# Will this change to a Trainium2 kernel pass its check?

The kernel runs 3 model parts in a row (opt350, modernb, gemma1b) on the 8 cores of one Trainium2 chip. It is written with Tile and Bass and kept as a source tree under src/, which a build step joins into one file. The check builds it, runs it in the instruction-level simulator with the race detector on, and compares the outputs with a reference. The source before the change passes.

## The change

~~~diff
--- a/src/common/arena.py
+++ b/src/common/arena.py
@@ -17,7 +17,7 @@
 class Arena:
     def __init__(self, nc):
         self.nc = nc
-        self.placed = {}
+        self.placed, self.bytes, self.exposed = {}, {}, []
         self.duos = [nc.alloc_psum_tensor(f"duo{i}", [128, 1024], F32) for i in range(4)]
     def place(self, name, span, at, shape, dtype=BF):
         first, room = SPANS[span]
@@ -27,7 +27,15 @@
         assert at % 32 == 0 and at + size <= room, (name, at, size, room)
         t = self.nc.alloc_sbuf_tensor_at(name, list(shape), dtype, offset=first + at)
         self.placed[name] = t
+        self.bytes[t.name] = (first + at, first + at + size)
         return t
+    def expose(self, *tensors):
+        self.exposed += [self.bytes[t.name] for t in tensors]
+    def private(self, t):
+        if t.name not in self.bytes:
+            return True
+        lo, hi = self.bytes[t.name]
+        return all(hi <= a or b <= lo for a, b in self.exposed)
     def tensors(self):
         return [*self.placed.values(), *self.duos]
 
--- a/src/common/section.py
+++ b/src/common/section.py
@@ -8,7 +8,10 @@
     def close(self, tensors):
         self.closer.eng.wait_ge(*self.closer.last()).then_inc(self.cx.fin, 1)
         self.count += 1
-        self.done[(self.cx.fin, self.count)] = [t[:] for t in tensors]
+        return self.set(self.count, tensors)
+    def set(self, count, tensors):
+        self.done[(self.cx.fin, count)] = [t[:] for t in tensors]
+        return count
     def free(self, marks, *tensors):
         self.closer.see(*marks)
         self.close(tensors)
@@ -19,12 +22,15 @@
     before = {i.name for i in nc.all_instructions()}
     state = Open(cx, closer)
     with cx.tc.tile_critical(name=name, done=state.done):
+        entered = state.close([])
         yield state
         for lane in cx.lanes:
             if lane is not closer and lane.n:
                 closer.see(lane.last())
         seen = names_in(i for i in nc.all_instructions() if i.name not in before)
         early = {ap.tensor.name for aps in state.done.values() for ap in aps}
-        state.close([t for t in cx.mem.tensors() if t.name in seen - early])
+        late = [t for t in cx.mem.tensors() if t.name in seen - early]
+        state.set(entered, [t for t in late if cx.mem.private(t)])
+        state.close([t for t in late if not cx.mem.private(t)])
     cx.in_order()
 
--- a/src/gemma1b/plan.py
+++ b/src/gemma1b/plan.py
@@ -68,6 +68,7 @@
     t.y2T = small("y2T", [128, KT, TOK], bf)
     t.y2 = small("y2", [TOK, D], bf)
     assert at <= 26176, at
+    m.expose(t.rows, t.x2, t.x2all, t.part_out, t.parts, t.y2)
     return t
 def cache(cx, name, s, tile):
     return (tile, cx.ins[f"gemma1b_{name}_past"][s, 0, :, :].rearrange("(p b) e -> p b e", b=BLK))
--- a/src/modernb/plan.py
+++ b/src/modernb/plan.py
@@ -56,6 +56,7 @@
     t.y1T = m.place("m_y1T", "act", 2560, [128, KT, 16])
     t.rows = m.place("m_rows", "act", 29728, [16, D])
     t.yT = m.place("m_yT", "act", 29152, [128, KT, OWN])
+    m.expose(*t.kv, t.first, t.last, t.mine, t.rows, t.y1)
     return t
 def rows(cx, t, names):
     return {n: (getattr(t, n)[:], cx.ins[f"modernb_w_{n[1:]}"][:, :].rearrange("(j p) n -> p j n", p=128)) for n in names}
--- a/src/opt350/plan.py
+++ b/src/opt350/plan.py
@@ -39,6 +39,7 @@
     t.part_in = [[m.place(f"o_part_in{h}{d}", "act", 23552 + 768 * (3 * h + d), [128, 4, OWN]) for d in range(3)]
                  for h in (0, 1)]
     t.tmp = m.place("o_tmp", "act", 3584, [OWN, D], F32)
+    m.expose(t.mixT, t.heads, t.x1T, t.x1P, t.y0, *t.part_out[0], *t.part_out[1], *t.part_in[0], *t.part_in[1])
     return t
 def qkv_loads(cx, t):
     ins = cx.ins
--- a/src/schedule.py
+++ b/src/schedule.py
@@ -26,6 +26,7 @@
     t, m, g = opt_plan.place(cx), modernb_plan.place(cx), gemma_plan.place(cx)
     y0_in = cx.mem.place("y0_in", "west", 0, [96, 7, 1024])
     y1_in = cx.mem.place("y1_in", "west", 0, [48, 7, 768])
+    cx.mem.expose(y0_in, y1_in)
     acc = cx.duos[3]
     flat = lambda x: x[:, :, :].rearrange("p a c -> p (a c)")
     with exchange.alltoall(cx, t.heads[:], t.mixT[:], "R p (S c) -> S p R c"):
~~~

## Review

The change marks some tensors as exposed; tensors of a section that share no byte with an exposed one, and that body.free has not already released, are released at the section's entry instead of its end. First question: how do Open, close, free and the section body in src/common/section.py use the done dictionary before the change?

~~~text
$ cat -n src/common/section.py | sed -n '1,60p'
1	from contextlib import contextmanager
2	def names_in(instructions):
3	    aps = [getattr(a, "bass_ap", None) for i in instructions for a in (*i.ins, *i.outs)]
4	    return {ap.tensor.name for ap in aps if ap is not None}
5	class Open:
6	    def __init__(self, cx, closer):
7	        self.cx, self.closer, self.done, self.count = cx, closer, {}, 0
8	    def close(self, tensors):
9	        self.closer.eng.wait_ge(*self.closer.last()).then_inc(self.cx.fin, 1)
10	        self.count += 1
11	        self.done[(self.cx.fin, self.count)] = [t[:] for t in tensors]
12	    def free(self, marks, *tensors):
13	        self.closer.see(*marks)
14	        self.close(tensors)
15	@contextmanager
16	def section(cx, name, closer=None):
17	    nc, closer = cx.nc, closer or cx.pool
18	    cx.in_order()
19	    before = {i.name for i in nc.all_instructions()}
20	    state = Open(cx, closer)
21	    with cx.tc.tile_critical(name=name, done=state.done):
22	        yield state
23	        for lane in cx.lanes:
24	            if lane is not closer and lane.n:
25	                closer.see(lane.last())
26	        seen = names_in(i for i in nc.all_instructions() if i.name not in before)
27	        early = {ap.tensor.name for aps in state.done.values() for ap in aps}
28	        state.close([t for t in cx.mem.tensors() if t.name in seen - early])
29	    cx.in_order()
~~~

Lines 8 to 11 show one wait and one increment of cx.fin per close, with the count starting at 0 in each section, and lines 26 to 28 release the section's tensors last. Who else in src/ uses fin, section, free or in_order?

~~~text
$ grep -rnE '\bfin\b|section\(|\.free\(|in_order|def see|def last|tile_critical|closer' src
src/opt350/layer.py:34:    with section(cx, "opt350_project"):
src/opt350/layer.py:44:    with section(cx, "opt350_up_own", cx.sp):
src/opt350/layer.py:48:    with section(cx, "opt350_peers") as body:
src/opt350/layer.py:53:        body.free([t.up_free], t.wup)
src/opt350/layer.py:55:    with section(cx, "opt350_peers_rest"):
src/opt350/layer.py:59:    with section(cx, "opt350_down_own") as body:
src/opt350/layer.py:64:        body.free([t.down_free], t.wdown)
src/gemma1b/layer.py:18:    with section(cx, "gemma1b_projections"):
src/gemma1b/layer.py:22:    with section(cx, "gemma1b_keys0", cx.sp):
src/gemma1b/layer.py:25:    with section(cx, "gemma1b_loads"):
src/gemma1b/layer.py:34:    with section(cx, "gemma1b_keys1"):
src/gemma1b/layer.py:39:    with section(cx, "gemma1b_attention"):
src/gemma1b/layer.py:55:    with section(cx, "gemma1b_mlp"):
src/gemma1b/layer.py:61:def last(cx, g):
src/gemma1b/layer.py:62:    with section(cx, "gemma1b_finish"):
src/modernb/layer.py:18:    with section(cx, "modernb_constants", cx.sp):
src/modernb/layer.py:25:    with section(cx, "modernb_slots"):
src/modernb/layer.py:30:    with section(cx, "modernb_keys"):
src/modernb/layer.py:37:    with section(cx, "modernb_queries", cx.sp):
src/modernb/layer.py:41:    with section(cx, "modernb_windows", cx.sp):
src/modernb/layer.py:47:    with section(cx, "modernb_attention") as body:
src/modernb/layer.py:58:        body.free([m.heads_free], m.wo)
src/modernb/layer.py:60:    with section(cx, "modernb_mlp") as body:
src/modernb/layer.py:63:        body.free([m.up_free], m.wgate, m.wup)
src/modernb/layer.py:66:    with section(cx, "modernb_out"):
src/schedule.py:32:        with section(cx, "opt350_heads"):
src/common/section.py:6:    def __init__(self, cx, closer):
src/common/section.py:7:        self.cx, self.closer, self.done, self.count = cx, closer, {}, 0
src/common/section.py:9:        self.closer.eng.wait_ge(*self.closer.last()).then_inc(self.cx.fin, 1)
src/common/section.py:11:        self.done[(self.cx.fin, self.count)] = [t[:] for t in tensors]
src/common/section.py:13:        self.closer.see(*marks)
src/common/section.py:16:def section(cx, name, closer=None):
src/common/section.py:17:    nc, closer = cx.nc, closer or cx.pool
src/common/section.py:18:    cx.in_order()
src/common/section.py:20:    state = Open(cx, closer)
src/common/section.py:21:    with cx.tc.tile_critical(name=name, done=state.done):
src/common/section.py:24:            if lane is not closer and lane.n:
src/common/section.py:25:                closer.see(lane.last())
src/common/section.py:29:    cx.in_order()
src/common/core.py:15:        self.fin = tc.alloc_semaphore("fin")
(52 lines in all)
~~~

The grep showed fin allocated at src/common/core.py line 15 and sections with closer cx.pool or cx.sp, and it cut 12 lines of the list. What do core.py's lanes, semaphores and in_order do, and is fin touched elsewhere there?

~~~text
$ cat -n src/common/core.py | sed -n '1,70p'
1	from src.common.arena import Arena
2	from src.common.lanes import Lane
3	from src.common.rings import DuoRing
4	from src.common.stream import Stream
5	class Core:
6	    def __init__(self, tc, ins, outs):
7	        nc = tc.nc
8	        self.tc, self.nc, self.ins, self.outs = tc, nc, ins, outs
9	        self.pe = Lane(tc, nc.tensor, "pe")
10	        self.act = Lane(tc, nc.scalar, "act")
11	        self.dve = Lane(tc, nc.vector, "dve")
12	        self.pool = Lane(tc, nc.gpsimd, "pool")
13	        self.sp = Lane(tc, nc.sync, "sp")
14	        self.lanes = (self.pe, self.act, self.dve, self.pool, self.sp)
15	        self.fin = tc.alloc_semaphore("fin")
16	        self.mem = Arena(nc)
17	        self.duos = self.mem.duos
18	        self.stream = Stream(tc, self.sp)
19	        self.ring = DuoRing(self.duos[:3])
20	        self.marks = {}
21	        self.vec_sem = [tc.alloc_semaphore("vec_sp"), tc.alloc_semaphore("vec_act")]
22	        self.own_sem = tc.alloc_semaphore("own")
23	        self.turn_sem = tc.alloc_semaphore("turn")
24	    def in_order(self):
25	        self.tc.no_sync_barrier()
26	    def read_pids(self, *lanes):
27	        for lane in lanes:
28	            lane.pid = lane.eng.partition_id()
~~~

The diff exposes y0_in and y1_in in src/schedule.py. In which order do sections and Tile-scheduled accesses alternate there, and which tensors do the Tile-scheduled accesses touch?

~~~text
$ cat -n src/schedule.py | sed -n '1,80p'
1	from types import SimpleNamespace
2	from src.common import exchange
3	from src.common.arena import F32
4	from src.common.consts import build_consts32, place_consts
5	from src.common.core import Core
6	from src.common.section import section
7	from src.gemma1b import layer as gemma
8	from src.gemma1b import plan as gemma_plan
9	from src.modernb import layer as modernb
10	from src.modernb import plan as modernb_plan
11	from src.opt350 import layer as opt
12	from src.opt350 import plan as opt_plan
13	def store(cx, out, own, slots, rows, lo, hi):
14	    nc = cx.nc
15	    nc.sync.dma_start(out=out[lo:hi, :], in_=own[lo:hi, :])
16	    theirs = out[rows:8 * rows, :].rearrange("(r p) f -> p r f", p=rows)[lo:hi]
17	    nc.sync.dma_start(out=theirs, in_=slots[lo:hi], cond=cx.sp.pid == 0)
18	def to_zero_rows(cx, slots, src, lo, hi, long=False):
19	    return exchange.to_zero(cx, [slots[lo:hi, r, :] for r in range(7)], src[lo:hi, :], long=long)
20	def run(tc, ins, outs):
21	    nc = tc.nc
22	    cx = Core(tc, ins, outs)
23	    cx.side = SimpleNamespace(duo=cx.duos[3], credit=[])
24	    cx.stat = cx.mem.place("stat", "const", 7168, [128, 64], F32)
25	    place_consts(cx)
26	    t, m, g = opt_plan.place(cx), modernb_plan.place(cx), gemma_plan.place(cx)
27	    y0_in = cx.mem.place("y0_in", "west", 0, [96, 7, 1024])
28	    y1_in = cx.mem.place("y1_in", "west", 0, [48, 7, 768])
29	    acc = cx.duos[3]
30	    flat = lambda x: x[:, :, :].rearrange("p a c -> p (a c)")
31	    with exchange.alltoall(cx, t.heads[:], t.mixT[:], "R p (S c) -> S p R c"):
32	        with section(cx, "opt350_heads"):
33	            opt.begin(cx, t)
34	            modernb.begin(cx, m)
35	            build_consts32(cx)
36	            opt.heads(cx, t)
37	    tokens = [[flat(t.x1P[:, d, 4 * h:4 * h + 4, :]) for d in range(3)] for h in (0, 1)]
38	    with exchange.four(cx, tokens[0] + tokens[1]) as peers:
39	        modernb.constants(cx, m, lambda: opt.open_project(cx, t))
40	        opt.project(cx, t, lambda: modernb.weights(cx, m, 1, [t.heads_in]))
41	        for h in (0, 1):
42	            peers.send(tokens[h], [flat(t.x1T[:, 4 * h:4 * h + 4, :])] * 3, h == 1)
43	    with exchange.four(cx, [flat(x) for half in t.part_in for x in half]) as peers:
44	        opt.up_own(cx, t)
45	        opt.peers(cx, t, lambda: (modernb.weights(cx, m, 2, [t.started]), gemma.key_weights(cx, g, t)))
46	        peers.send([flat(x) for x in t.part_in[0]], [flat(x) for x in t.part_out[0]], False)
47	        opt.peers_rest(cx, t)
48	        peers.send([flat(x) for x in t.part_in[1]], [flat(x) for x in t.part_out[1]], True)
49	        modernb.slots(cx, m)
50	    pieces = lambda x: [flat(x[:, 6 * h:6 * h + 6, :]) for h in (0, 1)]
51	    links = {-2: ([flat(m.kv[0])], [flat(m.last)]), -1: (pieces(m.kv[1]), pieces(m.mine)),
52	             1: (pieces(m.kv[2]), pieces(m.mine)), 2: ([flat(m.kv[3])], [flat(m.first)])}
53	    with exchange.neighbours(cx, links):
54	        opt.down_own(cx, t)
55	        gemma.first_weights(cx, g, t)
56	        modernb.keys(cx, m, t.y0, t.y0_marks, lambda: opt.rest(cx, t))
57	    with to_zero_rows(cx, y0_in, t.y0, 0, 48):
58	        modernb.queries(cx, m)
59	        gemma.turn_first(cx, g, t)
60	        modernb.windows(cx, m, acc)
61	    modernb.attention(cx, m, acc)
62	    gemma.attention_weights(cx, g, m)
63	    store(cx, outs[0], t.y0, y0_in, 96, 0, 48)
64	    with exchange.alltoall(cx, g.rows[:], m.rows[:], "R (S t) c -> S (R t) c"):
65	        modernb.feed(cx, m, acc)
66	    with to_zero_rows(cx, y1_in, m.y1, 0, 48):
67	        modernb.out(cx, m, acc)
68	        gemma.turn_second(cx, g)
69	    x2 = g.x2[:].rearrange("p j c -> p (j c)")
70	    with exchange.gather(cx, g.x2all[:].rearrange("p r j c -> p r (j c)"), x2, "R p c -> S p R c"):
71	        gemma.attention(cx, g, m)
72	    store(cx, outs[1], m.y1, y1_in, 48, 0, 48)
73	    with exchange.to_zero(cx, [g.parts[:, r, :] for r in range(7)], g.part_out[:]):
74	        gemma.feed(cx, g)
75	    with to_zero_rows(cx, y0_in, t.y0, 48, 96, long=True):
76	        pass
77	    store(cx, outs[0], t.y0, y0_in, 96, 48, 96)
78	    gemma.last(cx, g)
79	    nc.sync.dma_start(out=outs[2][:, :], in_=g.y2[:])
~~~

The grep showed the modernb sections at src/modernb/layer.py lines 18 to 66. Which functions there work outside a section, and which tensors do they touch?

~~~text
$ cat -n src/modernb/layer.py | sed -n '1,80p'
1	from concourse import mybir
2	from src.common.consts import N_FIRST, N_ROWS, turn_vectors
3	from src.common.section import section
4	from src.common.ahead import load_table
5	from src.modernb import bands, mlp, plan, qkv, scores, window
6	from src.modernb.enter import enter
7	from src.modernb.mix import mix
8	from src.modernb.probs import close_probs, open_probs
9	from src.modernb.project import add_heads, open_sum, second_norm
10	Gelu = mybir.ActivationFunctionType.Gelu_apprx_tanh
11	def begin(cx, m):
12	    m.w.update(cx.stream.run(plan.loads(cx, m, 0)))
13	    m.edge = cx.mem.place("m_edge", "act", 30 * 1024, [128, 512])
14	    m.tables = bands.load_turns(cx, m)
15	    m.built = bands.build(cx, m, m.edge)
16	    cx.dve.tick(cx.dve.eng.memset(m.v[:, :, :, 64:65], 1.0))
17	def constants(cx, m, first):
18	    with section(cx, "modernb_constants", cx.sp):
19	        first()
20	        cx.read_pids(cx.act)
21	        r, duo = cx.ring.take(cx.pe)
22	        cx.ring.give(r, bands.finish(cx, m, m.edge, m.built, m.tables, duo))
23	        cx.marks["vcols"] = turn_vectors(cx, cx.later_vec, cx.side.duo, N_FIRST, N_ROWS)
24	def slots(cx, m):
25	    with section(cx, "modernb_slots"):
26	        bands.clear_slots(cx, m)
27	def weights(cx, m, batch, after):
28	    m.w.update(cx.stream.run(plan.loads(cx, m, batch), after=after))
29	def keys(cx, m, y0, ready, meanwhile):
30	    with section(cx, "modernb_keys"):
31	        r, duo = cx.ring.take(cx.pe)
32	        mark = enter(cx, m, y0, ready, duo)
33	        cx.ring.give(r, mark, m.xT_mark)
34	        meanwhile()
35	        qkv.keys_values(cx, m, m.w, [mark], [])
36	def queries(cx, m):
37	    with section(cx, "modernb_queries", cx.sp):
38	        cx.read_pids(cx.sp)
39	        m.q_mark = qkv.queries(cx, m, m.w)
40	def windows(cx, m, acc):
41	    with section(cx, "modernb_windows", cx.sp):
42	        m.pad = cx.pool.tick(cx.pool.eng.memset(m.pT[:, 1152:1216], 0.0))
43	        m.opened = scores.open_scores(cx, m, [])
44	        open_sum(cx, m, acc, [])
45	        m.kv_free = [window.cut(cx, cx.dve, m, 0, 6), window.cut(cx, cx.act, m, 6, 6)]
46	def attention(cx, m, acc):
47	    with section(cx, "modernb_attention") as body:
48	        scores.close_scores(cx, m, m.opened, [m.kv_free[0], m.q_mark])
49	        scores.lower(cx, m)
50	        v = window.values(cx, m, [m.kv_free[1]])
51	        probs = open_probs(cx, m, [])
52	        aug = scores.shift(cx, m)
53	        p = close_probs(cx, m, probs, aug)
54	        load_table(cx, Gelu)
55	        mixT = mix(cx, m, [*p, *v, m.pad])
56	        m.heads_free = add_heads(cx, m, m.w, acc, [mixT])
57	        m.h2_mark = second_norm(cx, m, acc, m.heads_free)
58	        body.free([m.heads_free], m.wo)
59	def feed(cx, m, acc):
60	    with section(cx, "modernb_mlp") as body:
61	        hid = mlp.gate_up(cx, m, m.w, [m.h2_mark])
62	        m.up_free = cx.pe.last()
63	        body.free([m.up_free], m.wgate, m.wup)
64	        mlp.down(cx, m, m.w, acc, hid)
65	def out(cx, m, acc):
66	    with section(cx, "modernb_out"):
67	        mlp.turn_out(cx, m, [mlp.keep(cx, m, acc)])
~~~

The grep showed the opt350 sections at src/opt350/layer.py lines 34 to 64, with two early frees at lines 53 and 64. Which functions there work outside a section, and which tensors do they touch?

~~~text
$ cat -n src/opt350/layer.py | sed -n '1,80p'
1	from src.common.consts import FIRST_VECTORS, LATER_VECTORS, build_consts, load_vectors
2	from src.common.section import section
3	from src.common.stream import FULL
4	from src.common.ahead import warm
5	from src.opt350 import plan
6	from src.opt350.attention import attention
7	from src.opt350.config import OWN
8	from src.opt350.causal import build_masks
9	from src.opt350.ffn import add_peers, down, down_turned, hidden, own_base
10	from src.opt350.project import first_norm, open_projection, out_projection
11	from src.opt350.second_norm import rest as norm_rest
12	from src.opt350.second_norm import second_norm
13	def begin(cx, t):
14	    cx.read_pids(cx.dve)
15	    t.loaded = cx.stream.run(plan.qkv_loads(cx, t))
16	    cx.stream.limit, cx.stream.size = FULL
17	    t.w = cx.stream.run({**plan.small_loads(cx, t), **plan.out_load(cx, t), **plan.up_loads(cx, t, 0, 1)})
18	    cx.later_vec = load_vectors(cx, cx.sp, LATER_VECTORS)
19	    t.w.update(cx.stream.run({**plan.up_loads(cx, t, 1, 2), **plan.down_loads(cx, t)}))
20	    build_consts(cx)
21	    t.masks = build_masks(cx, t)
22	    t.w["xown"] = plan.load_own(cx, t)
23	    t.vec = load_vectors(cx, cx.act, FIRST_VECTORS)
24	    dve = cx.dve
25	    dve.tick(dve.eng.memset(t.shift[:], 0.0))
26	    t.ones = dve.tick(dve.eng.memset(t.v[:, :, :, 64:65], 1.0))
27	def heads(cx, t):
28	    warm(cx, 10)
29	    attention(cx, t)
30	def open_project(cx, t):
31	    t.open = cx.ring.take(cx.pe)
32	    open_projection(cx, t, t.w, t.open[1])
33	def project(cx, t, loads):
34	    with section(cx, "opt350_project"):
35	        r, acc = t.open
36	        marks = out_projection(cx, t, t.w, acc)
37	        loads()
38	        warm(cx, 6, cx.side.duo)
39	        s, duo = cx.ring.take(cx.pe)
40	        t.x1 = first_norm(cx, t, acc, marks, duo)
41	        cx.ring.give(r, t.scaled[0], t.scaled[1])
42	        cx.ring.give(s, *t.x1)
43	def up_own(cx, t):
44	    with section(cx, "opt350_up_own", cx.sp):
45	        cx.pe.see(*t.x1)
46	        t.hid_own = hidden(cx, t, t.w, t.x1T[:], 0, 1, [])
47	def peers(cx, t, loads):
48	    with section(cx, "opt350_peers") as body:
49	        t.hid_peers = hidden(cx, t, t.w, t.x1P[:].rearrange("p d j c -> p j d c"), 1, 3, [])
50	        t.up_free = cx.pe.last()
51	        down_turned(cx, t, t.w, 0, t.hid_peers)
52	        loads()
53	        body.free([t.up_free], t.wup)
54	def peers_rest(cx, t):
55	    with section(cx, "opt350_peers_rest"):
56	        down_turned(cx, t, t.w, 1, t.hid_peers)
57	def down_own(cx, t):
58	    acc = cx.duos[3]
59	    with section(cx, "opt350_down_own") as body:
60	        own_base(cx, t, acc, t.w)
61	        down(cx, t, t.w, acc, t.hid_own)
62	        marks = add_peers(cx, t, acc)
63	        t.down_free = cx.pe.last()
64	        body.free([t.down_free], t.wdown)
65	        warm(cx, 24)
66	        second_norm(cx, t, acc, marks)
67	def rest(cx, t):
68	    norm_rest(cx, t)
~~~

The PSUM duos are absent from bytes, so private is True. Does keep in src/modernb/mlp.py wait for PE's down before reading acc in the next section?

~~~text
$ cat -n src/modernb/mlp.py | sed -n '1,80p'
1	from concourse import mybir
2	from src.common.matmul import standing
3	from src.modernb.config import HT, KT, OWN
4	from src.modernb.project import N
5	ALU = mybir.AluOpType
6	Gelu = mybir.ActivationFunctionType.Gelu_apprx_tanh
7	GROUPS = ((0, 5), (5, 9))
8	def gate_up(cx, t, w, ready):
9	    pe, act, dve, ring = cx.pe, cx.act, cx.dve, cx.ring
10	    pe.see(*ready)
11	    marks = []
12	    for lo, hi in GROUPS:
13	        r, duo = ring.take(pe)
14	        n = (hi - lo) * OWN
15	        full = []
16	        for b, name in ((0, "wgate"), (1, "wup")):
17	            pe.see(w[name])
18	            full.append(standing(cx, duo[:, b * 512:], getattr(t, name), t.h2T, hi - lo, OWN, first=lo))
19	        act.see(full[0])
20	        gelu = t.gelu[:, lo:hi, :].rearrange("p m c -> p (m c)")
21	        g = act.tick(act.eng.activation(gelu, duo[:, 0:n], Gelu))
22	        dve.see(full[1], g)
23	        hid = t.hidT[:, lo:hi, :].rearrange("p m c -> p (m c)")
24	        mark = dve.tick(dve.eng.tensor_tensor(hid, duo[:, 512:512 + n], gelu, ALU.mult))
25	        ring.give(r, g, mark)
26	        marks.append(mark)
27	    return marks
28	def down(cx, t, w, acc, ready):
29	    pe, act, dve = cx.pe, cx.act, cx.dve
30	    pe.see(w["wdown"])
31	    for m in range(HT):
32	        if m in (0, 5):
33	            pe.see(ready[m // 5])
34	        for c in range(KT):
35	            last = pe.eng.matmul(acc[:, c * OWN:(c + 1) * OWN], lhsT=t.wdown[:, m, c * 128:(c + 1) * 128],
36	                                 rhs=t.hidT[:, m, :], start=False, stop=m == HT - 1 and c == KT - 1, skip_group_check=True)
37	    full = pe.tick(last)
38	    y = acc[:, 0:N].rearrange("p (j c) -> p j c", j=KT)
39	    dve.see(full)
40	    picked = dve.tick(dve.eng.tensor_copy(t.y1T[:], y[:, :, 1:32:2]))
41	    pe.see(picked)
42	    r, duo = cx.ring.take(pe)
43	    marks = []
44	    for b, lane in ((0, act), (1, dve)):
45	        for j in range(3):
46	            last = pe.eng.matmul(duo[0:16, b * 512 + j * 128:b * 512 + (j + 1) * 128], lhsT=t.y1T[:, 3 * b + j, :],
47	                                 rhs=cx.ident[:], start=j == 0, stop=j == 2)
48	        lane.see(pe.tick(last))
49	        copy = lane.eng.copy if lane is act else lane.eng.tensor_copy
50	        marks.append(lane.tick(copy(t.rows[:, b * 384:(b + 1) * 384], duo[0:16, b * 512:b * 512 + 384])))
51	    cx.ring.give(r, *marks)
52	def keep(cx, t, acc):
53	    return cx.act.tick(cx.act.eng.copy(t.yT[:], acc[:, 0:N].rearrange("p (j c) -> p j c", j=KT)))
54	def turn_out(cx, t, ready):
55	    pe, dve, ring = cx.pe, cx.dve, cx.ring
56	    pe.see(*ready)
57	    r, duo = ring.take(pe)
58	    for j in range(KT):
59	        bank = (j >= 3) * 512 + (j % 3) * 128
60	        last = pe.eng.matmul(duo[0:OWN, bank:bank + 128], lhsT=t.yT[:, j, :], rhs=cx.ident[:], start=j % 3 == 0, stop=j % 3 == 2)
61	    dve.see(pe.tick(last))
62	    src = duo[0:OWN, :].rearrange("p (b c) -> p b c", b=2)[:, :, 0:384]
63	    mark = dve.tick(dve.eng.tensor_copy(t.y1[:].rearrange("p (b c) -> p b c", b=2), src))
64	    ring.give(r, mark)
~~~

keep reads acc on ACT, and mlp.py line 48 has ACT wait for a later PE tick than full, so acc is covered there. Does turn_vectors carry a mark across modernb_constants?

~~~text
$ cat -n src/common/consts.py | sed -n '24,103p'
24	    pool = cx.pool
25	    cx.marks["ident"] = diagonal(cx, cx.ident, 128, 128)
26	    cx.marks["ones"] = pool.tick(pool.eng.memset(cx.ones[:], 1.0))
27	    pool.tick(pool.eng.memset(cx.mhalf[:], -0.5))
28	    cx.marks["odd"] = diagonal(cx, cx.odd, 96, 48, step=2, first=1)
29	def build_consts32(cx):
30	    pool = cx.pool
31	    cx.marks["ident32"] = diagonal(cx, cx.ident32, 128, 128)
32	    cx.marks["ones32"] = pool.tick(pool.eng.memset(cx.ones32[:], 1.0))
33	def numbered(*sizes):
34	    out, first = [], 0
35	    for name, n in sizes:
36	        out.append((name, first, n))
37	        first += n
38	    return out
39	VECTORS = numbered(
40	    ("opt350_b_q", 1), ("opt350_b_k", 1), ("opt350_b_v", 1), ("opt350_g_a", 8), ("opt350_b_a", 8), ("opt350_b_up", 8),
41	    ("modernb_g_a", 6), ("modernb_g_m", 6),
42	    ("gemma1b_g_a", 9), ("gemma1b_g_a2", 9), ("gemma1b_g_m", 9), ("gemma1b_g_m2", 9),
43	    ("gemma1b_g_qn", 2), ("gemma1b_g_kn", 2), ("gemma1b_cos", 1), ("gemma1b_sin", 1),
44	)
45	FIRST_VECTORS, LATER_VECTORS = VECTORS[:6], VECTORS[6:]
46	N_FIRST, N_ROWS = LATER_VECTORS[0][1], VECTORS[-1][1] + VECTORS[-1][2]
47	ROW = {name: (first, n) for name, first, n in VECTORS}
48	def column(cx, name, i=0):
49	    first, n = ROW[name]
50	    assert i < n
51	    return cx.vcols[:, first + i:first + i + 1]
52	def columns(cx, name):
53	    first, n = ROW[name]
54	    return cx.vcols[:, first:first + n]
55	def load_vectors(cx, lane, vectors):
56	    sem = cx.vec_sem[lane is cx.act]
57	    for name, first, n in vectors:
58	        src = cx.ins[name]
59	        flat = src[:, :].flatten() if len(src.shape) == 2 else src[:]
60	        lane.eng.dma_start(out=cx.vrows[first:first + n, :], in_=flat.rearrange("(r f) -> r f", f=128)).then_inc(sem, 16)
61	    return (sem, 16 * len(vectors))
62	def turn_vectors(cx, loaded, duo, first, end):
63	    pe, dve = cx.pe, cx.dve
64	    pe.see(loaded, cx.marks["ident"])
65	    bank = duo[:, 0:64].bitcast(BF)[:, 0:end]
66	    full = pe.tick(pe.eng.transpose(bank, cx.vrows[0:end, :], cx.ident[0:end, 0:end]))
67	    dve.see(full)
68	    return dve.tick(dve.eng.tensor_copy(cx.vcols[:, first:end], bank[:, first:end]))
~~~

turn_vectors at consts.py lines 66 to 68 reads duo 3 on DVE at the end of modernb_constants; src/opt350/layer.py line 38 then lets PE warm the same duo. Does out_projection, ahead of warm on PE, wait for that DVE tick or touch a tensor that still has an end wait?

~~~text
$ cat -n src/opt350/project.py | sed -n '1,60p'
1	from src.common.consts import column
2	from src.common.norm import Stats, row_stats, scale_rows
3	from src.common.turn import affine_out, turn_rows
4	from src.opt350.config import EPS, KT, OWN
5	def add_row(cx, t, acc, i, ready):
6	    pe = cx.pe
7	    pe.see(*ready)
8	    for n in (0, 1):
9	        cut = slice(n * 512, (n + 1) * 512)
10	        pe.eng.matmul(acc[0:OWN, cut], lhsT=cx.ones[OWN:OWN + 1, 0:OWN], rhs=t.gm[OWN:OWN + 1, i, cut], start=True, stop=False)
11	def open_projection(cx, t, w, acc):
12	    pe = cx.pe
13	    add_row(cx, t, acc, 0, [w["rows0"], cx.marks["ones"]])
14	    pe.see(w["xown"])
15	    for n in (0, 1):
16	        cut = slice(n * 512, (n + 1) * 512)
17	        pe.eng.matmul(acc[0:OWN, cut], lhsT=cx.ident[0:OWN, 0:OWN], rhs=t.xown[:, cut], start=False, stop=False)
18	def out_projection(cx, t, w, acc):
19	    pe = cx.pe
20	    pe.see(w["wo"])
21	    marks = []
22	    for n in (0, 1):
23	        cut = slice(n * 512, (n + 1) * 512)
24	        for s in range(KT):
25	            last = pe.eng.matmul(acc[0:OWN, cut], lhsT=t.heads[:, s, :], rhs=t.wo[:, s, cut], start=False, stop=s == KT - 1)
26	            if n == s == 0:
27	                t.heads_in = pe.tick(last)
28	        marks.append(pe.tick(last))
29	    return marks
30	def first_norm(cx, t, acc, marks, duo):
31	    st = Stats(cx.stat, OWN, 2)
32	    halves = [acc[0:OWN, 0:512], acc[0:OWN, 512:1024]]
33	    rstd, off = row_stats(cx, st, list(zip(halves, marks)), EPS)
34	    a = scale_rows(cx.act, cx, t.xn[:, 0:512], halves[0], st, [off])
35	    b = scale_rows(cx.dve, cx, t.xn[:, 512:1024], halves[1], st, [rstd])
36	    out, t.scaled = [], (a, b)
37	    for lane, first, n, at in ((cx.dve, 0, 5, 0), (cx.act, 5, 3, 512)):
38	        bank = duo[:, at:at + n * OWN]
39	        full = turn_rows(cx, bank, lambda j: t.xn[:, (first + j) * 128:(first + j + 1) * 128], n, OWN,
40	                         cx.ident[0:OWN, 0:OWN], [a, b])
41	        lane.see(full)
42	        for j in range(n):
43	            gain, bias = column(cx, "opt350_g_a", first + j), column(cx, "opt350_b_a", first + j)
44	            out.append(affine_out(lane, cx, t.x1T[:, first + j, :], bank[:, j * OWN:(j + 1) * OWN], gain, bias))
45	    return out
~~~

The order on PE in opt350_project is out_projection, warm on side.duo, then the next ring take. Does warm in src/common/ahead.py write that duo, at which columns, and does it wait for any mark?

~~~text
$ cat -n src/common/ahead.py | sed -n '1,40p'
1	def warm(cx, n, duo=None):
2	    pe = cx.pe
3	    pe.see(cx.marks["ones"])
4	    duo = duo or cx.ring.take(pe)[1]
5	    rhs = cx.ones[:].unsqueeze(1).to_broadcast([128, 4, 128])
6	    for _ in range(n):
7	        last = pe.eng.matmul(duo[:, 0:512], lhsT=cx.ones[:], rhs=rhs, start=True, stop=True)
8	    return pe.tick(last)
9	def load_table(cx, function):
10	    act = cx.act
11	    act.see(cx.marks["ones"])
12	    act.tick(act.eng.activation(cx.spare[0:1, 0:1], cx.ones[0:1, 0:1], function))
~~~

out_projection sees w["wo"] and reads heads and wo; warm sees marks["ones"] and writes duo columns 0 to 511, over the part of columns 0 to 63 that turn_vectors reads on DVE. The remaining step ahead of warm in opt350_project is loads(), which runs modernb.weights with t.heads_in through cx.stream. Does src/common/stream.py issue those loads and waits on the SP lane, or could it put a wait on PE?

~~~text
$ cat -n src/common/stream.py | sed -n '1,50p'
1	RING = 16
2	FULL = (14 << 18, 14 << 16)
3	LIGHT = (7 << 18, 7 << 16)
4	START = (6 << 18, 1 << 19)
5	class Stream:
6	    def __init__(self, tc, lane):
7	        self.lane = lane
8	        self.ring = [tc.alloc_semaphore(f"stream{i}") for i in range(RING)]
9	        self.count = 0
10	        self.flying = []
11	        self.limit, self.size = START
12	    def load(self, dst, src, after=()):
13	        self.lane.see(*after)
14	        size = 2
15	        for n in dst.shape:
16	            size *= n
17	        parts = min(-(-size // self.size), dst.shape[1]) if len(dst.shape) > 2 else 1
18	        cuts = [dst.shape[1] * i // parts for i in range(parts + 1)]
19	        marks = []
20	        for lo, hi in zip(cuts, cuts[1:]):
21	            piece = (dst, src) if parts == 1 else (dst[:, lo:hi], src[:, lo:hi])
22	            marks.append(self.piece(*piece, size // parts))
23	        return marks
24	    def piece(self, dst, src, size):
25	        turn, slot = divmod(self.count, RING)
26	        sem = self.ring[slot]
27	        while self.flying and (len(self.flying) >= RING or sum(n for _, n in self.flying) + size > self.limit):
28	            mark, _ = self.flying.pop(0)
29	            self.lane.see(mark)
30	        self.lane.eng.dma_start(out=dst, in_=src).then_inc(sem, 16)
31	        self.count += 1
32	        mark = (sem, 16 * (turn + 1))
33	        self.flying.append((mark, size))
34	        return mark
35	    def run(self, loads, after=()):
36	        return {name: self.load(dst, src, after) for name, (dst, src) in loads.items()}
~~~

src/common/stream.py waits on its own lane, SP; DuoRing hands out duos 0 to 2. Thus the read lines show no PE wait on the DVE copy of duo 3 ahead of warm.

## Verdict

1. The change adds a fin increment at each section's entry. The section's tensors that share no byte with an exposed one, and that body.free has not released, now count as finished there; the duos are absent from bytes, so private returns True for them.
2. Before, a later section's access that conflicted with the section's use of such a tensor waited for the end increment, made after the closer saw every other lane's last tick. Now the count for such a tensor no longer covers the section's own accesses to it, and another order, such as an explicit lane mark, has to.
3. Weightiest: modernb_constants ends with turn_vectors (consts.py 66-68). PE transposes into duo 3, and DVE copies columns from its first 64 F32 columns to vcols. In opt350_project, PE runs out_projection (sees w["wo"], reads heads and wo), SP gets loads, then warm(cx, 6, cx.side.duo) writes duo 3 columns 0-511, seeing marks["ones"] alone. DuoRing covers duos 0-2. The vcols mark comes after the mark of finish, and nothing read makes PE see it. It likely fires: DVE read against PE write.
4. keep reads acc on ACT, which saw a later PE tick (mlp.py 48); closed.

Forecast: data race.

## The check

~~~text
tile_stack_opt350_modernb_gemma1b.py: 50 modules, 2087 lines
E   concourse.bass_interp.WorkerRaceCondition: Worker process crashed during simulation: 1 (exit code 1), 2 (exit code 1), 3 (exit code 1), 4 (exit code 1), 5 (exit code 1), 6 (exit code 1), 7 (exit code 1), 8 (exit code 1)
E   Worker 1 raised bass_rust.PsumBankConflict: PSUM bank conflict (core 0): PE WRITE(duo3) and the earlier DVE READ(duo3) both use PSUM bank 6, partitions 0-31, and nothing orders them: the earlier instruction is DVE instruction #41 and engine PE is only synchronized with DVE instructions through #37. Two engines may not access one 2048-byte PSUM bank within the same 32-partition quadrant at the same time, reads included and whether or not their bytes overlap (here partitions 0-127 on DVE and 0-127 on PE): the bank is one single-ported RAM per partition and the hardware does not arbitrate. On trn2 the NEFF runs to completion and NRT reports TRAINIUM_NC_ERROR_TYPE_PSUM_COLLISION (NRT_EXEC_COMPLETED_WITH_ERR, code 1004), a colliding read can return corrupted data and a colliding Activation or DVE write is mostly dropped; measured for every pairing of a PE write, an Activation read or write and a DVE read or write in one block, clean across quadrants and across banks. Order the two with a semaphore wait, or put them on different banks. (neuron-cc's scheduler fences such pairs, in a pas
E   Prior Instruction I-958 : DVE TensorCopy wait:S[pe]>=49 out=[dt.float32@timed_kernel/vcols_101_set+27:[[128, 128], [1, 54]]] in=[dt.bfloat16@duo3_set+27:[[2048, 128], [1, 54]]]  update:S[dve]++1 layer=timed_kernel
E   Current Instruction I-999 :  PE Matmult out=[dt.float32@duo3_set:[[1024, 128], [1, 512]]] in=[dt.bfloat16@timed_kernel/ones_96_set:[[128, 128], [0, 4], [1, 128]], dt.bfloat16@timed_kernel/ones_96_set:[[128, 128], [1, 128]]] start_tensor_calc=True stop_tensor_calc=True tile_size=(128, 128) tile_position=(0, 0)  layer=timed_kernel
E   Prior READ AP: PhysicalAccessPattern(ap=[[2048, 128], [1, 54]], offset=27, dtype=dt.bfloat16, dynamic_ap_info=None, memref='duo3', memsetref='duo3_set', shape_register=None, bass_ap=None)
E   Current WRITE AP: PhysicalAccessPattern(ap=[[1024, 128], [1, 512]], offset=0, dtype=dt.float32, dynamic_ap_info=None, memref='duo3', memsetref='duo3_set', shape_register=None, bass_ap=None)
E   Prior Instruction Traceback:
E     File "test_sim_stack_opt350_modernb_gemma1b.py", line 1161, in test_tile_stack_opt350_modernb_gemma1b
E       _rtest()
E     File "test_sim_stack_opt350_modernb_gemma1b.py", line 867, in test_tile_stack_opt350_modernb_gemma1b
E       _ret = tile_stack_opt350_modernb_gemma1b_kernel(tc, ins, outs)
E     File "src/main.py:8, in tile_stack_opt350_modernb_gemma1b_kernel
E       schedule__run(tc, ins, outs)
E     File "src/schedule.py:40, in schedule__run
E       modernb_layer__constants(cx, m, lambda: opt350_layer__open_project(cx, t))
E     File "src/modernb/layer.py:23, in modernb_layer__constants
E       cx.marks["vcols"] = common_consts__turn_vectors(cx, cx.later_vec, cx.side.duo, common_consts__N_FIRST, common_consts__N_ROWS)
E     File "src/common/consts.py:68, in common_consts__turn_vectors
E       return dve.tick(dve.eng.tensor_copy(cx.vcols[:, first:end], bank[:, first:end]))
E   Current Instruction Traceback:
E     File "test_sim_stack_opt350_modernb_gemma1b.py", line 1161, in test_tile_stack_opt350_modernb_gemma1b
E       _rtest()
E     File "test_sim_stack_opt350_modernb_gemma1b.py", line 867, in test_tile_stack_opt350_modernb_gemma1b
E       _ret = tile_stack_opt350_modernb_gemma1b_kernel(tc, ins, outs)
E     File "src/main.py:8, in tile_stack_opt350_modernb_gemma1b_kernel
E       schedule__run(tc, ins, outs)
E     File "src/schedule.py:41, in schedule__run
E       opt350_layer__project(cx, t, lambda: modernb_layer__weights(cx, m, 1, [t.heads_in]))
E     File "src/opt350/layer.py:38, in opt350_layer__project
E       common_ahead__warm(cx, 6, cx.side.duo)
E     File "src/common/ahead.py:7, in common_ahead__warm
E       last = pe.eng.matmul(duo[:, 0:512], lhsT=cx.ones[:], rhs=rhs, start=True, stop=True)
E   (The other workers' errors are in this exception's `raised`, and on stderr.)
1 failed
~~~

## Finding the cause

The run reports the race: PE's warm on duo3 against the DVE copy of turn_vectors, PE being synchronized with DVE only through #37 of #41. A wait on marks["vcols"] should cure that pair; acc has later uses. In src/opt350/ffn.py, which lanes read acc, and which marks do own_base and down make PE see?

~~~text
$ cat -n src/opt350/ffn.py | sed -n '1,80p'
1	from concourse import mybir
2	from src.common.consts import column
3	from src.opt350.config import HT, KT, OWN
4	from src.opt350.project import add_row
5	ALU = mybir.AluOpType
6	Relu = mybir.ActivationFunctionType.Relu
7	def hidden(cx, t, w, xT, side, groups, ready):
8	    pe, act, dve, ring = cx.pe, cx.act, cx.dve, cx.ring
9	    n = groups * OWN
10	    per = 4 if groups == 1 else 1
11	    cols = slice(side * OWN, side * OWN + n)
12	    marks = []
13	    for g in range(0, HT, 2 * per):
14	        r, duo = ring.take(pe)
15	        ends = []
16	        for bank, lane in ((0, act), (1, dve)):
17	            tiles = range(g + bank * per, g + (bank + 1) * per)
18	            pe.see(w[f"wup{tiles[0] // 4}"], *ready)
19	            for i, hid in enumerate(tiles):
20	                out = duo[:, bank * 512 + i * n:bank * 512 + (i + 1) * n]
21	                for j in range(KT):
22	                    last = pe.eng.matmul(out, lhsT=t.wup[:, j, hid * 128:(hid + 1) * 128], rhs=xT[:, j], start=j == 0,
23	                                         stop=j == KT - 1)
24	                    if hid == j == 0:
25	                        t.started = pe.tick(last)
26	            lane.see(pe.tick(last))
27	            for i, hid in enumerate(tiles):
28	                src = duo[:, bank * 512 + i * n:bank * 512 + (i + 1) * n]
29	                bias = column(cx, "opt350_b_up", hid)
30	                if lane is act:
31	                    mark = lane.tick(lane.eng.activation(t.hidT[:, hid, cols], src, Relu, bias=bias, scale=1.0))
32	                else:
33	                    mark = lane.tick(lane.eng.tensor_scalar(t.hidT[:, hid, cols], src, bias, 0.0, op0=ALU.add, op1=ALU.max))
34	                marks.append(mark)
35	            ends.append(mark)
36	        ring.give(r, *ends)
37	    return marks
38	def down(cx, t, w, acc, ready):
39	    pe = cx.pe
40	    for n in (0, 1):
41	        cut = slice(n * 512, (n + 1) * 512)
42	        for m in range(HT):
43	            if n == 0:
44	                pe.see(ready[m], w[f"wdown{m // 4}"])
45	            pe.eng.matmul(acc[0:OWN, cut], lhsT=t.hidT[:, m, 0:OWN], rhs=t.wdown[:, m, cut], start=False, stop=False)
46	def down_turned(cx, t, w, h, ready):
47	    pe, act, dve, ring = cx.pe, cx.act, cx.dve, cx.ring
48	    for g in (0, 2):
49	        r, duo = ring.take(pe)
50	        ends = []
51	        for bank, lane in ((0, act), (1, dve)):
52	            c = 4 * h + g + bank
53	            out = duo[:, bank * 512:bank * 512 + 3 * OWN]
54	            for m in range(HT):
55	                pe.see(ready[m], w[f"wdown{m // 4}"])
56	                last = pe.eng.matmul(out, lhsT=t.wdown[:, m, c * 128:(c + 1) * 128], rhs=t.hidT[:, m, OWN:4 * OWN],
57	                                     start=m == 0, stop=m == HT - 1)
58	            lane.see(pe.tick(last))
59	            copy = lane.eng.copy if lane is act else lane.eng.tensor_copy
60	            for d in range(3):
61	                mark = lane.tick(copy(t.part_out[h][d][:, g + bank, :], out[:, d * OWN:(d + 1) * OWN]))
62	            ends.append(mark)
63	        ring.give(r, *ends)
64	def own_base(cx, t, acc, w):
65	    pe = cx.pe
66	    add_row(cx, t, acc, 1, [w["rows1"]])
67	    for n in (0, 1):
68	        for j in range(4):
69	            at = n * 512 + j * 128
70	            pe.eng.matmul(acc[0:OWN, at:at + 128], lhsT=t.x1T[:, 4 * n + j, :], rhs=cx.ident[:], start=False, stop=False)
71	def add_peers(cx, t, acc):
72	    pe = cx.pe
73	    marks = []
74	    for h in (0, 1):
75	        for d in range(3):
76	            for j in range(4):
77	                at = h * 512 + j * 128
78	                last = pe.eng.matmul(acc[0:OWN, at:at + 128], lhsT=t.part_in[h][d][:, j, :], rhs=cx.ident[:], start=False,
79	                                     stop=d == 2 and j == 3)
80	        marks.append(pe.tick(last))
~~~

ffn.py lines 38 to 45 and 64 to 80 show PE writing acc, with rows1 and ready among the marks; those lines show no ACT or DVE read of acc. norm.py was named by the imports. Which lanes run row_stats and affine_rows?

~~~text
$ cat -n src/common/norm.py | sed -n '1,50p'
1	from concourse import mybir
2	ALU = mybir.AluOpType
3	Identity = mybir.ActivationFunctionType.Identity
4	class Stats:
5	    def __init__(self, tile, rows, chunks, at=0):
6	        s = tile[0:rows, at:at + 6 * chunks + 4]
7	        self.words = s[:, 0:6 * chunks]
8	        self.word = [s[:, 6 * c:6 * c + 6] for c in range(chunks)]
9	        self.rows, m = rows, 6 * chunks
10	        self.pair, self.mean, self.var = s[:, m:m + 2], s[:, m:m + 1], s[:, m + 1:m + 2]
11	        self.rstd, self.off = s[:, m + 2:m + 3], s[:, m + 3:m + 4]
12	def row_stats(cx, st, parts, eps):
13	    dve, pool = cx.dve, cx.pool
14	    for c, (src, mark) in enumerate(parts):
15	        dve.see(mark)
16	        dve.tick(dve.eng.bn_stats(st.word[c], src))
17	    dve.see(dve.last())
18	    dve.do(dve.eng.bn_aggr(st.pair, st.words))
19	    pool.see(dve.tick(dve.eng.tensor_scalar_add(st.var, st.var, eps)))
20	    rstd = pool.do(pool.eng.tensor_tensor(st.rstd, st.var, cx.mhalf[0:st.rows, 0:1], ALU.pow))
21	    return rstd, pool.tick(pool.eng.tensor_scalar(st.off, st.mean, st.rstd, -1.0, op0=ALU.mult, op1=ALU.mult))
22	def scale_rows(lane, cx, out, src, st, ready):
23	    lane.see(*ready)
24	    if lane is cx.act:
25	        return lane.tick(lane.eng.activation(out, src, Identity, bias=st.off, scale=st.rstd))
26	    return lane.tick(lane.eng.tensor_scalar(out, src, st.mean, st.rstd, op0=ALU.subtract, op1=ALU.mult))
27	def affine_rows(cx, out, tmp, src, st, gain, bias, ready):
28	    dve = cx.dve
29	    dve.see(*ready)
30	    dve.do(dve.eng.scalar_tensor_tensor(tmp, src, st.mean, gain, op0=ALU.subtract, op1=ALU.mult))
31	    return dve.tick(dve.eng.scalar_tensor_tensor(out, tmp, st.rstd, bias, op0=ALU.mult, op1=ALU.add))
~~~

norm.py shows row_stats on DVE and Pool, and affine_rows on DVE. In src/modernb/qkv.py, do keys_values and queries give their duos back with the marks of the last readers?

~~~text
$ cat -n src/modernb/qkv.py | sed -n '1,70p'
1	from concourse import mybir
2	from src.common.matmul import standing
3	from src.modernb.config import EDGE, KT, OWN
4	ALU = mybir.AluOpType
5	N = KT * OWN
6	def project(cx, w, hT, bank, ready):
7	    cx.pe.see(*ready)
8	    return standing(cx, bank, w, hT, KT, OWN)
9	def turn_by_position(cx, t, out, raw, a, b, bank, rot_bank, full, ready):
10	    pe, act, dve = cx.pe, cx.act, cx.dve
11	    act.see(full)
12	    rounded = act.tick(act.eng.copy(raw[:].rearrange("p j c -> p (j c)"), bank))
13	    pe.see(rounded)
14	    swapped = pe.tick(pe.eng.matmul(rot_bank, lhsT=t.rot[:], rhs=raw[:].rearrange("p j c -> p (j c)"), start=True, stop=True))
15	    wide = lambda table: table[:].unsqueeze(1).to_broadcast([128, KT, OWN])
16	    shape = lambda x: x.rearrange("p (j c) -> p j c", j=KT)
17	    dve.see(rounded, *ready)
18	    dve.tick(dve.eng.tensor_tensor(a[:], shape(bank), wide(t.cosT), ALU.mult))
19	    dve.see(swapped)
20	    both = dve.do(dve.eng.tensor_tensor(b[:], shape(rot_bank), wide(t.sinT), ALU.mult))
21	    return both, dve.tick(dve.eng.tensor_tensor(out, a[:], b[:], ALU.add))
22	def keys_values(cx, t, w, ready, tables):
23	    ring, pe, act = cx.ring, cx.pe, cx.act
24	    r, duo = ring.take(pe)
25	    k = project(cx, t.wk, t.hT, duo[:, 0:N], [w["wk"], *ready])
26	    s, duo2 = ring.take(pe)
27	    pe.see(w["wv"])
28	    standing(cx, duo2, t.wv, t.hT, 4, OWN)
29	    read, turned = turn_by_position(cx, t, t.mine[:, 0:KT, :], t.kb, t.k1, t.k2, duo[:, 0:N], duo[:, 512:512 + N], k, tables)
30	    act.see(standing(cx, duo2[:, 4 * OWN:], t.wv, t.hT, 2, OWN, first=4))
31	    copied = act.tick(act.eng.copy(t.mine[:, KT:2 * KT, :], duo2[:, 0:N].rearrange("p (j c) -> p j c", j=KT)))
32	    ring.give(r, read)
33	    ring.give(s, copied)
34	    for lane, mark, tiles in ((cx.dve, turned, slice(0, KT)), (act, copied, slice(KT, 2 * KT))):
35	        lane.see(mark)
36	        copy = lane.eng.copy if lane is act else lane.eng.tensor_copy
37	        lane.tick(copy(t.first[:, tiles, :], t.mine[:, tiles, 0:EDGE]))
38	        lane.tick(copy(t.last[:, tiles, :], t.mine[:, tiles, OWN - EDGE:OWN]))
39	def queries(cx, t, w):
40	    ring, pe = cx.ring, cx.pe
41	    r, duo = ring.take(pe)
42	    q = project(cx, t.wq, t.hT, duo[:, 0:N], [w["wq"]])
43	    read, turned = turn_by_position(cx, t, t.qT[:], t.qb, t.q1, t.q2, duo[:, 0:N], duo[:, 512:512 + N], q, [])
44	    ring.give(r, read)
45	    return turned
~~~

src/modernb/scores.py gets an empty list in modernb_windows. Which tensors and duos does open_scores use there?

~~~text
$ cat -n src/modernb/scores.py | sed -n '1,70p'
1	from concourse import mybir
2	from src.common.rings import as_bf16
3	from src.modernb.config import KT, OWN, WIN
4	ALU = mybir.AluOpType
5	X = mybir.AxisListType.X
6	def open_scores(cx, t, ready):
7	    pe, ring = cx.pe, cx.ring
8	    pe.see(*ready)
9	    taken = [ring.take(pe), ring.take(pe)]
10	    banks = [taken[0][1][:, 0:512], taken[0][1][:, 512:1024], taken[1][1][:, 0:512]]
11	    for bank in banks:
12	        for p in (0, 64):
13	            s = slice(p, p + 64)
14	            rhs = t.mask[s, :].unsqueeze(1).to_broadcast([64, 2, WIN])
15	            pe.eng.matmul(bank[s, 0:2 * WIN], lhsT=cx.ident[s, s], rhs=rhs, start=True, stop=False)
16	    return taken, banks
17	def close_scores(cx, t, opened, ready):
18	    pe, dve, ring = cx.pe, cx.dve, cx.ring
19	    taken, banks = opened
20	    pe.see(*ready)
21	    marks = []
22	    for b, bank in enumerate(banks):
23	        for i in (0, 1):
24	            j = 2 * b + i
25	            for p in (0, 64):
26	                last = pe.eng.matmul(bank[p:p + OWN, i * WIN:(i + 1) * WIN], lhsT=t.qT[p:p + 64, j, :],
27	                                     rhs=t.win[p:p + 64, j, :], start=False, stop=i == 1)
28	        marks.append(pe.tick(last))
29	    view = taken[0][1][:, :].rearrange("p (b c) -> p b c", b=2)[:, :, 0:2 * WIN].rearrange("p b (i c) -> p b i c", i=2)
30	    dve.see(marks[1])
31	    a = dve.tick(dve.eng.tensor_reduce(t.neg[:, 0:4].rearrange("p (b i) -> p b i", b=2), view, X, ALU.max, negate=True))
32	    dve.see(marks[2])
33	    view = banks[2][:, 0:2 * WIN].rearrange("p (i c) -> p i c", i=2)
34	    b = dve.tick(dve.eng.tensor_reduce(t.neg[:, 4:6], view, X, ALU.max, negate=True))
35	    ring.give(taken[0][0], a)
36	    ring.give(taken[1][0], b)
37	    return b
38	def lower(cx, t):
39	    dve = cx.dve
40	    dve.see(dve.last())
41	    dve.do(dve.eng.tensor_copy(t.shift[:, :, 0], t.neg[:]))
42	    t.low = dve.tick(dve.eng.tensor_tensor(t.shift[:, :, 1], t.neg[:], t.shift[:, :, 0], ALU.subtract))
43	def shift(cx, t):
44	    pe, act, ring = cx.pe, cx.act, cx.ring
45	    pe.see(t.low)
46	    r, duo = ring.take(pe)
47	    bank = as_bf16(duo)[0:12, 0:128]
48	    act.see(pe.tick(pe.eng.transpose(bank, t.shift[:].rearrange("p j two -> p (j two)"), cx.ident[:])))
49	    mark = act.tick(act.eng.copy(t.aug[:], bank))
50	    ring.give(r, mark)
51	    return mark
~~~

norm.py lines 27 to 31 put affine_rows on DVE; qkv.py lines 32, 33 and 44 give duos back with marks; open_scores takes two ring duos and writes them, reading mask. How does window.py's cut order its writes of win against other sections, and does values wait for pad or v?

~~~text
$ cat -n src/modernb/window.py | sed -n '1,60p'
1	from src.common.rings import as_bf16
2	from src.modernb.config import HALF, KT, OWN
3	PIECES = [(64, None, 0, 48), (0, 0, 0, 16), (16, 1, 0, 48), (112, 2, 0, 48), (160, 3, 0, 16)]
4	def cut(cx, lane, t, first, tiles):
5	    copy = lane.eng.tensor_copy if lane is not cx.act else lane.eng.copy
6	    for col, slot, tok, n in PIECES:
7	        src = t.mine if slot is None else t.kv[slot]
8	        out = t.win[:, first:first + tiles, col:col + n]
9	        mark = lane.tick(copy(out, src[:, first:first + tiles, tok:tok + n]))
10	    return mark
11	def values(cx, t, ready):
12	    pe, act, dve, ring = cx.pe, cx.act, cx.dve, cx.ring
13	    pe.see(*ready)
14	    r, duo = ring.take(pe)
15	    out = []
16	    for k, lane in ((0, act), (1, dve)):
17	        bank = as_bf16(duo)[0:HALF, k * 1024:k * 1024 + KT * 128]
18	        for j in range(KT):
19	            last = pe.eng.transpose(bank[:, j * 128:(j + 1) * 128], t.win[:, KT + j, k * HALF:(k + 1) * HALF], cx.ident[:])
20	        lane.see(pe.tick(last))
21	        src = bank.rearrange("p (h e) -> p h e", e=64)
22	        copy = lane.eng.copy if lane is act else lane.eng.tensor_copy
23	        out.append(lane.tick(copy(t.v[:, k, :, 0:64], src)))
24	    ring.give(r, *out)
25	    return out
~~~

window.py line 9 copies from mine and kv, with no wait of its own in cut; values waits for ready. Which waits and engines do the lines of src/common/colnorm.py show around the banks that PE writes?

~~~text
$ grep -rnE . src/common/colnorm.py
1:from concourse import mybir
2:ALU = mybir.AluOpType
3:Square = mybir.ActivationFunctionType.Square
4:def sum_tiles(cx, bank, src, ready):
5:    pe = cx.pe
6:    pe.see(*ready)
7:    tiles = src.shape[1]
8:    for j in range(tiles):
9:        last = pe.eng.matmul(bank, lhsT=cx.ones[:], rhs=src[:, j, :], start=j == 0, stop=j == tiles - 1)
10:    return pe.tick(last)
11:def sum_down(cx, cell, src, ones, ready):
12:    pe = cx.pe
13:    pe.see(*ready)
14:    tiles = src.shape[1]
15:    for j in range(tiles):
16:        last = pe.eng.matmul(cell, lhsT=src[:, j, :], rhs=ones[:, 0:1], start=j == 0, stop=j == tiles - 1)
17:    return pe.tick(last)
18:def spread_power(cx, t, n, cell, wide, count, eps, ready):
19:    pe, dve, pool = cx.pe, cx.dve, cx.pool
20:    dve.see(*ready)
21:    pool.see(dve.tick(dve.eng.tensor_scalar(t.ms[0:n, :], cell, 1.0 / count, eps, op0=ALU.mult, op1=ALU.add)))
22:    dve.see(pool.tick(pool.eng.tensor_tensor(t.rstd[0:n, :], t.ms[0:n, :], cx.mhalf[0:n, 0:1], ALU.pow)))
23:    mark = dve.tick(dve.eng.tensor_scalar_mul(t.diag[0:n, 0:n], cx.ident32[0:n, 0:n], t.rstd[0:n, 0:1]))
24:    pe.see(mark)
25:    return pe.tick(pe.eng.matmul(wide, lhsT=cx.ones32[0:n, :], rhs=t.diag[0:n, 0:n], start=True, stop=True))
26:def norm_tiles(cx, t, out, v, gain, eps, bank, ready):
27:    act, dve = cx.act, cx.dve
28:    tiles, n = v.shape[1], v.shape[2]
29:    act.see(*ready)
30:    rounded = act.tick(act.eng.copy(t.vb[:], v))
31:    mark = sum_tiles(cx, bank[:, 0:n], t.vb[:], [rounded])
32:    dve.see(rounded)
33:    dve.do(dve.eng.tensor_copy(t.c[:], v))
34:    dve.see(mark)
35:    mean = bank[:, 0:n].unsqueeze(1).to_broadcast([128, tiles, n])
36:    c = dve.tick(dve.eng.scalar_tensor_tensor(t.c[:], mean, -1.0 / (128 * tiles), t.c[:], op0=ALU.mult, op1=ALU.add))
37:    act.see(c)
38:    squared = act.tick(act.eng.activation(t.sqb[:], t.c[:], Square))
39:    dve.see(c)
40:    dve.tick(dve.eng.tensor_tensor(t.cg[:], t.c[:], gain.unsqueeze(2).to_broadcast([128, tiles, n]), ALU.mult))
(45 lines in all)
~~~

add_heads and close_scores stand ahead of norm_tiles in modernb_attention. How does src/modernb/enter.py use ready before its duo and xT are written, and are its last marks returned?

~~~text
$ grep -rnE . src/modernb/enter.py
1:from concourse import mybir
2:from src.common.consts import columns
3:from src.common.norm import Stats, row_stats
4:from src.common.turn import turn_rows
5:from src.modernb.config import D, EPS, KT, OWN
6:ALU = mybir.AluOpType
7:def gained(cx, lane, out, bank, name):
8:    gain = columns(cx, name).unsqueeze(2).to_broadcast([128, KT, OWN])
9:    return lane.tick(lane.eng.tensor_tensor(out, bank.rearrange("p (j c) -> p j c", j=KT), gain, ALU.mult))
10:def enter(cx, t, y0, ready, duo):
11:    act, dve = cx.act, cx.dve
12:    st = Stats(cx.stat, 96, 2, at=16)
13:    parts = [(y0[:, 0:384], ready[0]), (y0[:, 384:D], ready[1])]
14:    rstd, _ = row_stats(cx, st, parts, EPS)
15:    dve.see(rstd)
16:    mark = dve.tick(dve.eng.tensor_scalar(t.h[:], y0[:, 0:D], st.mean, st.rstd, op0=ALU.subtract, op1=ALU.mult))
17:    bank = duo[:, 0:KT * OWN]
18:    full = turn_rows(cx, bank, lambda j: t.h[:, j * 128:(j + 1) * 128], KT, OWN, cx.odd[:], [mark])
19:    dve.see(full)
20:    mark = gained(cx, dve, t.hT[:], bank, "modernb_g_a")
21:    full = turn_rows(cx, duo[:, 512:512 + KT * OWN], lambda j: y0[:, j * 128:(j + 1) * 128], KT, OWN, cx.odd[:], [])
22:    act.see(full)
23:    t.xT_mark = act.tick(act.eng.copy(t.xT[:].rearrange("p j c -> p (j c)"), duo[:, 512:512 + KT * OWN]))
24:    return mark
~~~

The zero blocks written by the pool, such as the pads, need a chain to PE. Do the lines of src/gemma1b/rms.py show a pool step whose mark is returned?

~~~text
$ grep -rnE . src/gemma1b/rms.py
1:from concourse import mybir
2:from src.common.colnorm import spread_power
3:from src.gemma1b.config import EPS
4:ALU = mybir.AluOpType
5:X = mybir.AxisListType.X
6:def sum_squares(cx, src, sq, folded, part, ready):
7:    dve = cx.dve
8:    dve.see(*ready)
9:    dve.do(dve.eng.tensor_tensor(sq, src, src, ALU.mult))
10:    with cx.nc.allow_low_precision(reason="only the result of the sum may be bf16"):
11:        return dve.tick(dve.eng.tensor_reduce(part, folded, X, ALU.add))
12:def inverse_rms(cx, t, part, n, count, bank, mark):
13:    pe, dve, pool = cx.pe, cx.dve, cx.pool
14:    pe.see(mark)
15:    if n > 2:
16:        full = pe.tick(pe.eng.matmul(bank[0:n, 0:1], lhsT=part, rhs=cx.ones32[:, 0:1], start=True, stop=True))
17:        return bank[:, 32:32 + n], spread_power(cx, t, n, bank[0:n, 0:1], bank[:, 32:32 + n], count, EPS, [full])
18:    full = pe.tick(pe.eng.matmul(bank[:, 0:n], lhsT=cx.ones[:], rhs=part, start=True, stop=True))
19:    dve.see(full)
20:    pool.see(dve.tick(dve.eng.tensor_scalar(t.ms2[:, 0:n], bank[:, 0:n], 1.0 / count, EPS, op0=ALU.mult, op1=ALU.add)))
21:    return t.rstd2[:, 0:n], pool.tick(pool.eng.tensor_tensor(t.rstd2[:, 0:n], t.ms2[:, 0:n], cx.mhalf[:, 0:n], ALU.pow))
22:def by_gain(cx, out, src, gain, ready=()):
23:    dve = cx.dve
24:    dve.see(*ready)
25:    c = out.shape[-1]
26:    return dve.tick(dve.eng.tensor_tensor(out, src, gain.unsqueeze(2).to_broadcast([*gain.shape, c]), ALU.mult))
~~~

The shown lines of colnorm.py and enter.py put explicit marks between PE, ACT and DVE around the banks they use, and rms.py line 21 has a pool step whose mark it returns; the cut list of colnorm.py hid its last lines. Does a PE wait on marks["vcols"] ahead of warm let the kernel pass?

The message names PE's matmul in warm (ahead.py line 7, called at src/opt350/layer.py line 38) writing PSUM bank 6 of duo3, while the TensorCopy of turn_vectors on DVE (consts.py line 68) may still read it. That copy is DVE instruction #41; PE is synchronized only through #37. Its mark goes to cx.marks["vcols"], but warm sees marks["ones"] alone. Before the change PE waited for the end count of modernb_constants, made after SP had seen DVE's last tick. In section.py the change now lists private tensors under the entry count, and private in arena.py returns True for duo3, as place never recorded it. PE can therefore pass on the entry count, with nothing that orders it after the copy.

~~~diff
--- a/src/opt350/layer.py
+++ b/src/opt350/layer.py
@@ -35,6 +35,7 @@
         r, acc = t.open
         marks = out_projection(cx, t, t.w, acc)
         loads()
+        cx.pe.see(cx.marks["vcols"])
         warm(cx, 6, cx.side.duo)
         s, duo = cx.ring.take(cx.pe)
         t.x1 = first_norm(cx, t, acc, marks, duo)
~~~

PE waits for the DVE tick of the vcols copy before warm writes duo3, so this bank conflict should go away. The kernel likely passes; the early release stays. A further unmarked pair between later sections remains possible, since some files were not opened.

~~~text
tile_stack_opt350_modernb_gemma1b.py: 50 modules, 2088 lines
Relative error of output 0 in the simulator: 3.932e-03
Relative error of output 1 in the simulator: 6.187e-03
Relative error of output 2 in the simulator: 8.921e-03
1 passed
~~~

## Why

In the changed src/common/section.py, tensors of a section that body.free has not released and for which private in src/common/arena.py returns True are listed under the entry count of fin. duo3 is one: place never recorded it in bytes. At the end of modernb_constants, turn_vectors reads duo3 on DVE; in opt350_project, warm writes duo3 on PE, seeing marks["ones"]. The first run reported a PsumBankConflict on bank 6: DVE instruction #41, PE synchronized only through #37. With cx.pe.see(cx.marks["vcols"]) before warm as its one addition, the kernel passed. No run put duo3 alone back under the end count.

In these runs, PE's warm after DVE's copy held with duo3 under the end count of modernb_constants, or with a PE wait on the copy's mark, and failed with duo3 under the entry count and no such wait.

Read before the verdict: src/common/section.py:1-60, src/common/core.py:1-70, src/schedule.py:1-80, src/modernb/layer.py:1-80, src/opt350/layer.py:1-80, src/modernb/mlp.py:1-80, src/common/consts.py:24-103, src/opt350/project.py:1-60, src/common/ahead.py:1-40, src/common/stream.py:1-50.
